# Will this change to a Trainium2 kernel pass its check?

The kernel runs 3 model parts in a row (w2v, aftf, olmo1) on the 8 cores of one Trainium2 chip. It is written with Tile and Bass and kept as a source tree under src/, which a build step joins into one file. The check builds it, runs it in the instruction-level simulator with the race detector on, and compares the outputs with a reference. The source before the change passes.

## The change

~~~diff
--- a/src/aftf/load.py
+++ b/src/aftf/load.py
@@ -3,17 +3,19 @@
 def vectors(K):
     nc, i, s = K.nc, K.ins, K.A["vec2_b"]
     for name, c, n in (("g_a", GA, 8), ("b_a", BA, 8), ("b_q", BQ, 1), ("b_k", BK, 1), ("b_v", BV, 1), ("g_m", GM, 8), ("b_m", BM, 8)):
-        nc.scalar.dma_start(out=s[:, c : c + n], in_=i["aftf_" + name][:].rearrange("(p k) -> p k", k=n))
-    nc.scalar.dma_start(out=s[:, BUP : BUP + 4], in_=i["aftf_b_mup"][:].rearrange("(j p) -> p j", p=128), allow_slow_non_contiguous=True)
-    nc.gpsimd.tensor_copy(K.A["vec2"][:, 0:39], s[:, 0:39])
-    nc.scalar.dma_start(out=K.A["bkrow"][:, :], in_=i["aftf_b_k"][:].unsqueeze(0))
+        nc.sync.dma_start(out=s[:, c : c + n], in_=i["aftf_" + name][:].rearrange("(p k) -> p k", k=n))
+    nc.sync.dma_start(out=s[:, BUP : BUP + 4], in_=i["aftf_b_mup"][:].rearrange("(j p) -> p j", p=128), allow_slow_non_contiguous=True)
+    nc.sync.dma_start(out=K.A["bkrow"][:, :], in_=i["aftf_b_k"][:].unsqueeze(0))
+def cast(K):
+    K.nc.gpsimd.tensor_copy(K.A["vec2"][:, 0:39], K.A["vec2_b"][:, 0:39])
 def biases(K):
     nc, i = K.nc, K.ins
-    nc.scalar.dma_start(out=K.A["bo2"][:, :], in_=i["aftf_b_o"][:].unsqueeze(0).broadcast_to([64, 1024]))
-    nc.scalar.dma_start(out=K.A["bd2"][:, :], in_=i["aftf_b_mdown"][:].unsqueeze(0).broadcast_to([64, 1024]))
+    nc.sync.dma_start(out=K.A["bo2"][:, :], in_=i["aftf_b_o"][:].unsqueeze(0).broadcast_to([64, 1024]))
+    nc.sync.dma_start(out=K.A["bd2"][:, :], in_=i["aftf_b_mdown"][:].unsqueeze(0).broadcast_to([64, 1024]))
+def positions(K):
+    return [blocked(K, "pos", "aftf_pos")]
 def early(K):
     return [
-        blocked(K, "pos", "aftf_pos"),
         *(folded(K, f"w{n}2", "aftf_w_" + n) for n in "kvq"),
         folded(K, "wup2", "aftf_w_mup"),
         blocked(K, "wdn2", "aftf_w_mdown"),
--- a/src/aftf/mix.py
+++ b/src/aftf/mix.py
@@ -1,4 +1,5 @@
 from src.aftf.config import BQ, BV
+from src.aftf.near import columns
 from src.common.section import section
 from src.common.types import ACTF, ALU, AX
 def project(K, s, bank, w, bias_row=None):
@@ -21,8 +22,7 @@
     nc = K.nc
     s.pe.wait(ready)
     for r in range(4):
-        cols = slice(128 * r, 512)
-        step = nc.tensor.matmul(K.A.bank(bank)[:, cols], lhsT=src[:, r, :], rhs=K.A["nearT"][:, r, cols], start=r == 0, stop=r == 3, skip_group_check=True)
+        step = nc.tensor.matmul(K.A.bank(bank)[:, 128 * r : 512], lhsT=src[:, r, :], rhs=K.A["nearT"][:, columns(r)], start=r == 0, stop=r == 3, skip_group_check=True)
     return s.pe.tick(step)
 def run(K):
     nc, a = K.nc, K.A
--- a/src/aftf/near.py
+++ b/src/aftf/near.py
@@ -1,5 +1,8 @@
 from src.common.section import section
 from src.common.types import ACTF, ALU, AX
+def columns(r):
+    start = (0, 512, 896, 1152)[r]
+    return slice(start, start + 512 - 128 * r)
 def run(K):
     nc, a = K.nc, K.A
     pos, nearT, m = a["pos"], a["nearT"], a["negmax"]
@@ -18,7 +21,7 @@
             for t in range(r, 4):
                 step = nc.tensor.transpose(ps[:, 128 * t : 128 * t + 128], pos[:, t, 128 * r : 128 * r + 128], a["ident"][:, :])
             s.dve.wait(s.pe.tick(step))
-            emptied.append(s.dve.tick(nc.vector.tensor_copy(nearT[:, r, 128 * r : 512], ps[:, 128 * r : 512])))
+            emptied.append(s.dve.tick(nc.vector.tensor_copy(nearT[:, columns(r)], ps[:, 128 * r : 512])))
         s.last(s.pe, pos, a["ident"])
         s.last(s.act, m)
         s.last(s.dve, nearT, a.pair[2])
--- a/src/aftf/plan.py
+++ b/src/aftf/plan.py
@@ -2,7 +2,7 @@
 KB = 1024
 PLAN = {
     "pos": (42 * KB, (128, 4, 512), BF16, 0, 9),
-    "nearT": (16 * KB, (128, 4, 512), BF16, 6, 10),
+    "nearT": (156 * KB + 256, (128, 1280), BF16, 0, 10),
     "wq2": (22 * KB, (128, 8, 128), BF16, 0, 10),
     "wk2": (24 * KB, (128, 8, 128), BF16, 0, 10),
     "wv2": (20 * KB, (128, 8, 128), BF16, 0, 10),
@@ -10,7 +10,7 @@
     "wdn2": (34 * KB, (128, 4, 1024), BF16, 0, 14),
     "wo2": (70 * KB, (128, 8, 1024), BF16, 8, 12),
     "x1_s": (123 * KB + 512, (128, 8, 64), BF16, 8, 10),
-    "x1_d": (135 * KB, (128, 8, 512), BF16, 0, 10),
+    "x1_d": (135 * KB, (128, 8, 512), BF16, 7, 10),
     "heT": (62 * KB, (128, 512), BF16, 10, 10),
     "hvT": (63 * KB, (128, 512), BF16, 10, 10),
     "sig": (64 * KB, (128, 512), BF16, 10, 10),
@@ -30,9 +30,9 @@
     "bo2": (199 * KB, (64, 1024), BF16, 5, 8),
     "bd2": (201 * KB, (64, 1024), BF16, 5, 15),
     "vec2": (197 * KB + 160, (128, 40), F32, 0, 15),
-    "vec2_b": (198 * KB, (128, 40), BF16, 0, 5),
+    "vec2_b": (198 * KB, (128, 40), BF16, 0, 7),
     "stg2": (197 * KB + 512, (128, 3, 16), F32, 4, 15),
-    "negmax": (198 * KB + 512, (128, 8), F32, 5, 10),
+    "negmax": (198 * KB + 512, (128, 8), F32, 0, 10),
     "bkrow": (198 * KB + 128, (1, 128), BF16, 0, 10),
 }
 
--- a/src/common/arena.py
+++ b/src/common/arena.py
@@ -17,7 +17,7 @@
         check(plan)
         base = nc.lookup_mloc(slab).addr
         self.t = {n: nc.alloc_sbuf_tensor_at(n, list(s), t, offset=base + o) for n, (o, s, t, _, _) in plan.items()}
-        for name, shape in (("y0_root", [1280, 1024]), ("y1_root", [512, 1024]), ("y2_root", [256, 2048])):
+        for name, shape in (("y0_root", [1280, 1024]), ("y1_root", [512, 1024]), ("y2_root0", [128, 2048]), ("y2_root1", [128, 2048])):
             self.t[name] = nc.dram_tensor(name, shape, BF16)
         self.pair = [nc.alloc_psum_tensor(f"pair{i}", [128, 2, 512], F32) for i in range(PAIRS)]
     def __getitem__(self, name):
--- a/src/common/project.py
+++ b/src/common/project.py
@@ -1,16 +1,22 @@
 from src.common import norms
 from src.common.section import section
 from src.common.types import ALU
-def run(K, p):
-    nc, a = K.nc, K.A
-    mix, w, x, z, T = a[p.mix], a[p.w], a[p.x], a[p.z], p.T
-    sc = a[p.scratch][0:T, p.row, :]
+def matmuls(K, p):
+    nc, a, T = K.nc, K.A, p.T
+    mix, w = a[p.mix], a[p.w]
     with section(K, "project_" + p.x) as s:
         for half in range(2):
+            for r in range(8):
+                cols = slice(512 * half, 512 * half + 512)
+                mm = nc.tensor.matmul(a.bank(p.bank + half)[0:T, :], lhsT=mix[:, r, :], rhs=w[:, r, cols], start=r == 0, stop=r == 7)
+            s.pe.tick(mm)
+        s.last(s.pe, mix, w, a.pair[p.bank // 2])
+def norm(K, p):
+    nc, a, T = K.nc, K.A, p.T
+    x, z, sc = a[p.x], a[p.z], a[p.scratch][0:T, p.row, :]
+    with section(K, "norm_" + p.x) as s:
+        for half in range(2):
             ps, cols = a.bank(p.bank + half), slice(512 * half, 512 * half + 512)
-            for r in range(8):
-                mm = nc.tensor.matmul(ps[0:T, :], lhsT=mix[:, r, :], rhs=w[:, r, cols], start=r == 0, stop=r == 7)
-            s.dve.wait(s.pe.tick(mm))
             s.dve.wait(s.dve.tick(nc.vector.tensor_tensor(out=x[:, cols], in0=x[:, cols], in1=ps[0:T, :], op=ALU.add)))
             ready = s.dve.tick(nc.vector.bn_stats(out=sc[:, 2 + 6 * half : 8 + 6 * half], in_=x[:, cols]))
         ready = norms.rstd(s, nc, sc, p.eps, a["power"][0:T, 0:1], norms.mean_var(s, nc, sc, ready))
@@ -18,7 +24,6 @@
         ready = s.dve.tick(norms.normalize(nc, z[0:T, :], x[:, :], sc))
         s.pool.wait(ready)
         s.pool.tick(nc.gpsimd.tensor_tensor(out=x[:, :], in0=x[:, :], in1=a[p.after][0:T, :], op=ALU.add))
-        s.last(s.pe, mix, w)
         s.last(s.dve, z, a.pair[p.bank // 2])
         s.last(s.pool, x, a[p.scratch], a["power"], a[p.after])
 def columns(K, p):
--- a/src/common/stores.py
+++ b/src/common/stores.py
@@ -5,8 +5,8 @@
         return [(rows(dst, first, step, 32 * rank, 32), src[32 * h : 32 * h + 32, :]) for h, (first, step) in enumerate(stripes)]
     exchange.to_root(K, dst, parts)
 def send_columns(K, dst, src):
-    exchange.to_root(K, dst, lambda rank: [(dst[:, 256 * rank : 256 * rank + 256].rearrange("(i p) n -> p i n", i=2), src[:, :, :])])
-def store(K, out, src):
+    exchange.to_root(K, dst, lambda rank: [(dst[:, 256 * rank : 256 * rank + 256], src[:, :])])
+def store(K, out, src, row=0):
     with K.tc.If(K.rank == 0):
-        K.nc.sync.dma_start(out=K.outs[out][:, :], in_=src[:, :])
+        K.nc.sync.dma_start(out=K.outs[out][row : row + src.shape[0], :], in_=src[:, :])
 
--- a/src/olmo1/down.py
+++ b/src/olmo1/down.py
@@ -5,23 +5,19 @@
     nc.gpsimd.memset(f[:, :], 0.0)
     nc.gpsimd.affine_select(out=f[:, :], in_=f[:, :], pattern=[[-1, 224]], compare_op=ALU.not_equal, fill=1.0, base=96, channel_multiplier=1)
     nc.gpsimd.tensor_copy(b[:, :], f[:, :])
-def run(K):
+def run(K, i):
     nc, a = K.nc, K.A
-    sel, res, y, dn = a["sel"], a["res3"], a["y3"], [a[f"dn{q}"] for q in range(4)]
-    with section(K, "down_olmo1") as s:
-        hid = [a[f"hid3_d{q}"] for q in range(4)]
-        out = [a.bank(4 + 2 * i)[:, 0:256] for i in range(2)]
-        for i in range(2):
-            for r in range(4):
-                nc.tensor.matmul(out[i], lhsT=sel[:, 96 - 32 * r : 224 - 32 * r], rhs=res[:, 4 * i + r, :], start=r == 0, stop=False)
+    sel, res, y, out = a["sel"], a["res3"], a[f"y3_{i}"], a.bank(4 + 2 * i)[:, 0:256]
+    with section(K, f"down_olmo1_{i}") as s:
+        for r in range(4):
+            nc.tensor.matmul(out, lhsT=sel[:, 96 - 32 * r : 224 - 32 * r], rhs=res[:, 4 * i + r, :], start=r == 0, stop=False)
         for j in range(8):
-            for i in range(2):
-                for r in range(8):
-                    c = 256 * (j % 2) + 128 * i
-                    step = nc.tensor.matmul(out[i], lhsT=hid[j // 2][:, r, c : c + 128], rhs=dn[j // 2][:, r, j % 2, :], start=False, stop=j == 7 and r == 7)
-                if j == 7:
-                    s.dve.wait(s.pe.tick(step))
-                    s.dve.tick(nc.vector.tensor_copy(y[:, i, :], out[i]))
-        s.last(s.pe, *hid, sel, res, *dn)
-        s.last(s.dve, y, a.pair[2], a.pair[3])
+            hid, dn, c = a[f"hid3_d{j // 2}"], a[f"dn{j // 2}"], 256 * (j % 2) + 128 * i
+            for r in range(8):
+                step = nc.tensor.matmul(out, lhsT=hid[:, r, c : c + 128], rhs=dn[:, r, j % 2, :], start=False, stop=j == 7 and r == 7)
+            s.last(s.pe, hid, dn)
+        s.dve.wait(s.pe.tick(step))
+        s.dve.tick(nc.vector.tensor_copy(y[:, :], out))
+        s.last(s.pe, sel, res)
+        s.last(s.dve, y, a.pair[2 + i])
 
--- a/src/olmo1/load.py
+++ b/src/olmo1/load.py
@@ -1,7 +1,8 @@
 def vectors(K):
     nc, s = K.nc, K.A["vec3_b"]
-    nc.scalar.dma_start(out=s[:, :].rearrange("p (h k) -> p h k", h=2), in_=K.ins["olmo1_g_m"][:].rearrange("(h p k) -> p h k", h=2, k=8))
-    nc.gpsimd.tensor_copy(K.A["vec3"][:, :], s[:, :])
+    nc.sync.dma_start(out=s[:, :].rearrange("p (h k) -> p h k", h=2), in_=K.ins["olmo1_g_m"][:].rearrange("(h p k) -> p h k", h=2, k=8))
+def cast(K):
+    K.nc.gpsimd.tensor_copy(K.A["vec3"][:, :], K.A["vec3_b"][:, :])
 def gate_up(K, q):
     c, loads = slice(256 * q, 256 * q + 256), []
     for w, src in (("gate", "w_gate"), ("upw", "w_up")):
--- a/src/olmo1/plan.py
+++ b/src/olmo1/plan.py
@@ -3,8 +3,8 @@
 GATE_AT = (0, 46, 86, 70)
 DOWN_AT = (26, 34, 181, 143)
 PLAN = {
-    **{f"gate{i}": (GATE_AT[i] * KB, (128, 2, 8, 256), BF16, (8, 9, 12, 13)[i], 16) for i in range(4)},
-    **{f"upw{i}": (GATE_AT[i] * KB + 8 * KB, (128, 2, 8, 256), BF16, (8, 9, 12, 13)[i], 16) for i in range(4)},
+    **{f"gate{i}": (GATE_AT[i] * KB, (128, 2, 8, 256), BF16, (2, 2, 12, 13)[i], 16) for i in range(4)},
+    **{f"upw{i}": (GATE_AT[i] * KB + 8 * KB, (128, 2, 8, 256), BF16, (2, 2, 12, 13)[i], 16) for i in range(4)},
     **{f"dn{i}": (DOWN_AT[i] * KB, (128, 8, 2, 256), BF16, (15, 15, 14, 14)[i], 17) for i in range(4)},
     "z3_s": (67 * KB, (128, 16, 32), BF16, 15, 16),
     "z3_d": (135 * KB, (128, 8, 512), BF16, 11, 16),
@@ -15,7 +15,7 @@
     **{f"hid3_d{q}": ((102 + 8 * q) * KB, (128, 8, 512), BF16, 16, 17) for q in range(4)},
     "sg0": (178 * KB, (128, 256), F32, 16, 16),
     "sg1": (179 * KB, (128, 256), F32, 16, 16),
-    "y3": (177 * KB, (128, 2, 256), BF16, 17, 17),
+    **{f"y3_{i}": (177 * KB + 512 * i, (128, 256), BF16, 17, 17) for i in range(2)},
     "y2c": (16 * KB, (32, 8, 256), BF16, 15, 17),
     "vec3": (197 * KB + 320, (128, 16), F32, 0, 15),
     "vec3_b": (197 * KB + 384, (128, 16), BF16, 0, 5),
--- a/src/schedule.py
+++ b/src/schedule.py
@@ -22,94 +22,104 @@
             stages(K)
 def stages(K):
     a, load_ = K.A, K.stream.issue
-    A, B, (C, D) = GROUP["A"], GROUP["B"], aftf_groups.STRIPES
+    A, B, (C, D), P = GROUP["A"], GROUP["B"], aftf_groups.STRIPES, aftf_groups.PROJECT
     load_(K, "first", load.first(K))
     load.vectors(K)
     load.biases(K)
+    load_(K, "heads", aftf_load.positions(K) + load.heads(K))
     consts.make(K)
-    with exchange.round_of(K, 9, "h0_d0", "h0_d1", "mixA_d", "mixB_d", "hA_d", "hB_d", "pA_d0", "pA_d1", "x1_d"):
+    with exchange.round_of(K, 7, "h0_d0", "h0_d1", "mixA_d", "mixB_d", "hA_d", "pA_d0", "pA_d1"):
         w2v_enter.run(K, 0)
-        load.cast(K)
+        load.cast(K, 0, 16)
         for b in range(2):
             project.columns(K, w2v_enter.COLUMNS[b])
             gather_rows(K, f"h0_d{b}", f"h0_s{b}")
             if b == 0:
                 w2v_enter.run(K, 1)
+        load.cast(K, 16, 39)
         load.residual(K)
+        near.run(K)
         qkv.run(K, 0)
         qkv.run(K, 1, load.second(K) + aftf_load.early(K))
+        aftf_load.vectors(K)
+        olmo1_load.vectors(K)
+        aftf_load.biases(K)
         both = attend.Attend(K, (w2v.A, w2v.B))
         attend.steps(K, both, 12)
         scatter(K, "mixA_d", "mixA_s")
-        aftf_load.vectors(K)
-        olmo1_load.vectors(K)
-        aftf_load.biases(K)
-        attend.steps(K, both, 3)
-        project.run(K, A)
-        attend.steps(K, both, 2)
+        attend.steps(K, both, 4)
+        project.matmuls(K, A)
+        project.norm(K, A)
         project.columns(K, A)
         gather_rows(K, "hA_d", "hA_s")
-        attend.steps(K, both, 4)
-        mlp.run(K, A, range(4))
+        attend.steps(K, both, 5)
+        mlp.run(K, A, range(4), loads=olmo1_load.gate_up(K, 0) + olmo1_load.gate_up(K, 1))
         mlp.run(K, A, downs=range(4), beside=both)
         scatter(K, "pA_d0", "pA_s0")
         mlp.run(K, A, downs=range(4, 8))
         scatter(K, "pA_d1", "pA_s1")
         scatter(K, "mixB_d", "mixB_s")
-        near.run(K)
+        aftf_load.cast(K)
+        olmo1_load.cast(K)
+    with exchange.round_of(K, 5, "x1_d", "hB_d", "mix2_d", "h2_d0", "h2_d1"):
         finish.run(K, A)
         enter.run(K, a["yA"])
-        load_(K, "olmo1_0", olmo1_load.gate_up(K, 0))
-        project.run(K, B)
+        project.matmuls(K, B)
         project.columns(K, aftf_groups.ENTER)
         gather_rows(K, "x1_d", "x1_s")
+        project.norm(K, B)
         project.columns(K, B)
         gather_rows(K, "hB_d", "hB_s")
         load_(K, "aftf_late", aftf_load.late(K))
-    mix.run(K)
-    mlp.run(K, B, range(4), loads=olmo1_load.gate_up(K, 1))
-    with exchange.round_of(K, 11, "y0_root", "mix2_d", "h2_d0", "h2_d1", "p2_0_d0", "p2_0_d1", "p2_1_d0", "p2_1_d1", "pB_d0", "pB_d1", "z3_d"):
+        mix.run(K)
         scatter(K, "mix2_d", "mix2_s")
-        mlp.run(K, B, downs=(0, 1, 2, 3))
-        project.run(K, aftf_groups.PROJECT)
-        mlp.run(K, B, downs=(4, 5))
+        mlp.run(K, B, range(3))
+        project.matmuls(K, P)
+        project.norm(K, P)
+        mlp.run(K, B, (3,))
         for p in (C, D):
             project.columns(K, p)
             gather_rows(K, p.hd, p.h)
-        mlp.run(K, B, downs=(6, 7))
-        mlp.run(K, C, range(4), range(4), loads=olmo1_load.gate_up(K, 2) + olmo1_load.gate_up(K, 3))
+        mlp.run(K, B, downs=(0, 1, 2, 3))
+    with exchange.round_of(K, 8, "y0_root", "p2_0_d0", "p2_0_d1", "p2_1_d0", "p2_1_d1", "pB_d0", "pB_d1", "z3_d"):
+        mlp.run(K, C, range(4), range(4), loads=olmo1_load.gate_up(K, 3))
         scatter(K, "p2_0_d0", "p2_0_s0")
         mlp.run(K, C, downs=range(4, 8))
         scatter(K, "p2_0_d1", "p2_0_s1")
         mlp.run(K, D, range(4))
         finish.run(K, C)
         olmo1_enter.run(K, a["y2"])
-        mlp.run(K, D, downs=range(2))
+        mlp.run(K, B, downs=(4, 5))
         olmo1_enter.columns(K)
         exchange.gather(K, a["z3_d"][:, :, :], a["z3_s"][:, :, :].rearrange("p c t -> p (c t)"))
+        mlp.run(K, B, downs=(6, 7), loads=olmo1_load.gate_up(K, 2))
         scatter(K, "pB_d0", "pB_s0")
         scatter(K, "pB_d1", "pB_s1")
-        mlp.run(K, D, downs=range(2, 8))
+        mlp.run(K, D, downs=range(8))
         scatter(K, "p2_1_d0", "p2_1_s0")
         scatter(K, "p2_1_d1", "p2_1_s1")
         stores.send_stripes(K, a["y0_root"], w2v.A.stripes, a["yA"])
+        gateup.quarter(K, 0)
         finish.run(K, B)
         finish.run(K, D)
-    with exchange.round_of(K, 8, "y0_root", "y1_root", "res3", "hid3_d0", "hid3_d1", "hid3_d2", "hid3_d3", "y2_root"):
+    with exchange.round_of(K, 9, "y0_root", "y1_root", "res3", "hid3_d0", "hid3_d1", "hid3_d2", "hid3_d3", "y2_root0", "y2_root1"):
         scatter(K, "res3", "y2c")
         down.selector(K)
         load_(K, "olmo1_4", olmo1_load.down(K, 0) + olmo1_load.down(K, 1) + olmo1_load.down(K, 2) + olmo1_load.down(K, 3))
         for q in range(4):
-            gateup.quarter(K, q)
+            if q:
+                gateup.quarter(K, q)
             exchange.gather(K, a[f"hid3_d{q}"][:, :, :], a[f"hid3_s{q}"][:, :, :].rearrange("p j t -> p (j t)"))
-            if q == 0:
+            if q == 1:
                 stores.send_stripes(K, a["y0_root"], w2v.B.stripes, a["yB"])
                 stores.send_stripes(K, a["y1_root"], ((0, 1), (256, 1)), a["y2"])
         stores.store(K, 0, a["y0_root"])
         stores.store(K, 1, a["y1_root"])
-        down.run(K)
-        stores.send_columns(K, a["y2_root"], a["y3"])
-    stores.store(K, 2, a["y2_root"])
+        for i in range(2):
+            down.run(K, i)
+            stores.send_columns(K, a[f"y2_root{i}"], a[f"y3_{i}"])
+    for i in range(2):
+        stores.store(K, 2, a[f"y2_root{i}"], 128 * i)
 def gather_rows(K, dst, src):
     exchange.gather(K, K.A[dst][:, :, :], K.A[src][:, :, :].rearrange("p k t -> p (k t)"))
 def scatter(K, dst, src):
--- a/src/w2v/load.py
+++ b/src/w2v/load.py
@@ -13,16 +13,18 @@
         t = K.A[f"x{g.name}b"]
         for h, (start, step) in enumerate(g.stripes):
             out.append((t, t[32 * h : 32 * h + 32, :], rows(x, start, step, K.rank * 32, 32)))
-    return out + [folded(K, f"w{n}1", "w2v_w_" + n) for n in "vkq"]
+    return out
+def heads(K):
+    return [folded(K, f"w{n}1", "w2v_w_" + n) for n in "vkq"]
 def second(K):
     return [blocked(K, "wo1", "w2v_w_o"), folded(K, "wup1", "w2v_w_up"), blocked(K, "wdn1", "w2v_w_down")]
 def vectors(K):
     nc, i, s = K.nc, K.ins, K.A["vec1_b"]
-    for name, c, n in (("g_a", GA, 8), ("b_a", BA, 8), ("b_q", BQ, 1), ("b_k", BK, 1), ("b_v", BV, 1), ("g_m", GM, 8), ("b_m", BM, 8)):
+    for name, c, n in (("g_a", GA, 8), ("b_a", BA, 8), ("b_v", BV, 1), ("b_k", BK, 1), ("b_q", BQ, 1), ("g_m", GM, 8), ("b_m", BM, 8)):
         nc.scalar.dma_start(out=s[:, c : c + n], in_=i["w2v_" + name][:].rearrange("(p k) -> p k", k=n))
     nc.scalar.dma_start(out=s[:, BUP : BUP + 4], in_=i["w2v_b_up"][:].rearrange("(j p) -> p j", p=128), allow_slow_non_contiguous=True)
-def cast(K):
-    K.nc.gpsimd.tensor_copy(K.A["vec1"][:, 0:39], K.A["vec1_b"][:, 0:39])
+def cast(K, c0, c1):
+    K.nc.gpsimd.tensor_copy(K.A["vec1"][:, c0:c1], K.A["vec1_b"][:, c0:c1])
 def biases(K):
     nc, i, a = K.nc, K.ins, K.A
     nc.scalar.dma_start(out=a["bo1"][:, :], in_=i["w2v_b_o"][:].unsqueeze(0).broadcast_to([96, 1024]))
--- a/src/w2v/plan.py
+++ b/src/w2v/plan.py
@@ -1,22 +1,22 @@
 from src.common.types import BF16, F32
 KB = 1024
 PLAN = {
-    **{f"xe{b}": ((155 + 2 * b) * KB, (80, 1024), BF16, 0, 0) for b in range(2)},
-    **{f"h0_s{b}": (159 * KB + 1280 * b, (128, 8, 80), BF16, 0, 1) for b in range(2)},
+    **{f"xe{b}": ((46 + 2 * b) * KB, (80, 1024), BF16, 0, 0) for b in range(2)},
+    **{f"h0_s{b}": (50 * KB + 1280 * b, (128, 8, 80), BF16, 0, 1) for b in range(2)},
     **{f"h0_d{b}": (10 * KB * b, (128, 8, 640), BF16, 0, 1) for b in range(2)},
     "wq1": (121 * KB, (128, 8, 128), BF16, 0, 1),
     "wk1": (123 * KB, (128, 8, 128), BF16, 0, 1),
     "wv1": (125 * KB, (128, 8, 128), BF16, 0, 1),
     "vT": (190 * KB, (128, 640), BF16, 1, 1),
-    "qA": (46 * KB, (128, 512), BF16, 1, 6),
-    "qB": (47 * KB, (128, 768), BF16, 1, 6),
-    "kT": (48 * KB + 512, (128, 1280), BF16, 1, 6),
-    "v": (51 * KB, (128, 10, 128), BF16, 1, 6),
-    "p0": (54 * KB, (128, 640), BF16, 2, 6),
-    "p1": (54 * KB + 1280, (128, 640), BF16, 2, 6),
-    "p2": (54 * KB + 2560, (128, 640), BF16, 2, 6),
-    "p3": (54 * KB + 3840, (128, 640), BF16, 2, 6),
-    **{f"pT{i}": ((0, 181)[i // 2] * KB + 4480 * (i % 2), (128, 5, 448), BF16, 2, 6) for i in range(4)},
+    "qA": (135 * KB, (128, 512), BF16, 1, 6),
+    "qB": (136 * KB, (128, 768), BF16, 1, 6),
+    "kT": (137 * KB + 512, (128, 1280), BF16, 1, 6),
+    "v": (140 * KB, (128, 10, 128), BF16, 1, 6),
+    "p0": (142 * KB + 512, (128, 640), BF16, 2, 6),
+    "p1": (142 * KB + 1792, (128, 640), BF16, 2, 6),
+    "p2": (142 * KB + 3072, (128, 640), BF16, 2, 6),
+    "p3": (142 * KB + 4352, (128, 640), BF16, 2, 6),
+    **{f"pT{i}": ((181 * KB, 147 * KB + 512)[i // 2] + 4480 * (i % 2), (128, 5, 448), BF16, 2, 6) for i in range(4)},
     "wo1": (70 * KB, (128, 8, 1024), BF16, 0, 7),
     "wup1": (86 * KB, (128, 8, 512), BF16, 0, 9),
     "wdn1": (94 * KB, (128, 4, 1024), BF16, 0, 11),
@@ -31,8 +31,8 @@
     "hA_s": (121 * KB, (128, 8, 64), BF16, 4, 6),
     "hB_s": (122 * KB, (128, 8, 96), BF16, 7, 9),
     "hA_d": (127 * KB, (128, 8, 512), BF16, 0, 6),
-    "hB_d": (143 * KB, (128, 8, 768), BF16, 0, 9),
-    "hidA": (155 * KB, (128, 4, 512), BF16, 6, 6),
+    "hB_d": (143 * KB, (128, 8, 768), BF16, 7, 9),
+    "hidA": (159 * KB, (128, 4, 512), BF16, 6, 6),
     "hidB": (159 * KB, (128, 4, 768), BF16, 9, 11),
     **{f"pA_s{h}": (165 * KB + 4096 * h, (128, 8, 256), BF16, 6, 8) for h in range(2)},
     **{f"pA_d{h}": (173 * KB + 4096 * h, (128, 8, 256), BF16, 0, 8) for h in range(2)},
@@ -40,7 +40,7 @@
     **{f"pB_d{h}": (143 * KB + 6144 * h, (128, 8, 384), BF16, 11, 13) for h in range(2)},
     "yA": (193 * KB, (64, 1024), BF16, 8, 10),
     "yB": (195 * KB, (96, 1024), BF16, 13, 14),
-    "vec1_b": (199 * KB, (128, 40), BF16, 0, 0),
+    "vec1_b": (199 * KB, (128, 40), BF16, 0, 1),
     "vec1": (197 * KB, (128, 40), F32, 0, 13),
     "bo1": (66 * KB, (96, 1024), BF16, 0, 1),
     "bd1": (68 * KB, (96, 1024), BF16, 0, 13),
~~~

## Review

The diff changes three plans, splits exchange rounds in src/schedule.py and moves loads between queues. This read is to show the old order of sections and rounds, against which each moved load, gather and matmul can be compared.

~~~text
$ cat -n src/schedule.py | sed -n '1,80p'
1	from src.aftf import enter, mix, near
2	from src.aftf import groups as aftf_groups
3	from src.aftf import load as aftf_load
4	from src.aftf import plan as aftf_plan
5	from src.common import arena, consts, exchange, finish, mlp, project, stores
6	from src.common.context import Kernel
7	from src.olmo1 import down, gateup
8	from src.olmo1 import enter as olmo1_enter
9	from src.olmo1 import load as olmo1_load
10	from src.olmo1 import plan as olmo1_plan
11	from src.w2v import attend, load, qkv
12	from src.w2v import enter as w2v_enter
13	from src.w2v import config as w2v
14	from src.w2v import plan as w2v_plan
15	from src.w2v.groups import GROUP
16	PLAN = {**consts.PLAN, **w2v_plan.PLAN, **aftf_plan.PLAN, **olmo1_plan.PLAN}
17	def run(tc, ins, outs):
18	    nc = tc.nc
19	    with nc.sbuf_tensor("arena", [128, arena.SIZE // 4], arena.F32) as slab:
20	        K = Kernel(tc, ins, outs, arena.Arena(nc, slab, PLAN))
21	        with tc.manual_schedule():
22	            stages(K)
23	def stages(K):
24	    a, load_ = K.A, K.stream.issue
25	    A, B, (C, D) = GROUP["A"], GROUP["B"], aftf_groups.STRIPES
26	    load_(K, "first", load.first(K))
27	    load.vectors(K)
28	    load.biases(K)
29	    consts.make(K)
30	    with exchange.round_of(K, 9, "h0_d0", "h0_d1", "mixA_d", "mixB_d", "hA_d", "hB_d", "pA_d0", "pA_d1", "x1_d"):
31	        w2v_enter.run(K, 0)
32	        load.cast(K)
33	        for b in range(2):
34	            project.columns(K, w2v_enter.COLUMNS[b])
35	            gather_rows(K, f"h0_d{b}", f"h0_s{b}")
36	            if b == 0:
37	                w2v_enter.run(K, 1)
38	        load.residual(K)
39	        qkv.run(K, 0)
40	        qkv.run(K, 1, load.second(K) + aftf_load.early(K))
41	        both = attend.Attend(K, (w2v.A, w2v.B))
42	        attend.steps(K, both, 12)
43	        scatter(K, "mixA_d", "mixA_s")
44	        aftf_load.vectors(K)
45	        olmo1_load.vectors(K)
46	        aftf_load.biases(K)
47	        attend.steps(K, both, 3)
48	        project.run(K, A)
49	        attend.steps(K, both, 2)
50	        project.columns(K, A)
51	        gather_rows(K, "hA_d", "hA_s")
52	        attend.steps(K, both, 4)
53	        mlp.run(K, A, range(4))
54	        mlp.run(K, A, downs=range(4), beside=both)
55	        scatter(K, "pA_d0", "pA_s0")
56	        mlp.run(K, A, downs=range(4, 8))
57	        scatter(K, "pA_d1", "pA_s1")
58	        scatter(K, "mixB_d", "mixB_s")
59	        near.run(K)
60	        finish.run(K, A)
61	        enter.run(K, a["yA"])
62	        load_(K, "olmo1_0", olmo1_load.gate_up(K, 0))
63	        project.run(K, B)
64	        project.columns(K, aftf_groups.ENTER)
65	        gather_rows(K, "x1_d", "x1_s")
66	        project.columns(K, B)
67	        gather_rows(K, "hB_d", "hB_s")
68	        load_(K, "aftf_late", aftf_load.late(K))
69	    mix.run(K)
70	    mlp.run(K, B, range(4), loads=olmo1_load.gate_up(K, 1))
71	    with exchange.round_of(K, 11, "y0_root", "mix2_d", "h2_d0", "h2_d1", "p2_0_d0", "p2_0_d1", "p2_1_d0", "p2_1_d1", "pB_d0", "pB_d1", "z3_d"):
72	        scatter(K, "mix2_d", "mix2_s")
73	        mlp.run(K, B, downs=(0, 1, 2, 3))
74	        project.run(K, aftf_groups.PROJECT)
75	        mlp.run(K, B, downs=(4, 5))
76	        for p in (C, D):
77	            project.columns(K, p)
78	            gather_rows(K, p.hd, p.h)
79	        mlp.run(K, B, downs=(6, 7))
80	        mlp.run(K, C, range(4), range(4), loads=olmo1_load.gate_up(K, 2) + olmo1_load.gate_up(K, 3))
~~~

The w2v plan moves xe, h0_s, qA, qB, kT, v, p0 to p3, pT and hidA. This read is to show every other w2v tile's offset and lifetime, so that shared bytes can be worked out.

~~~text
$ cat -n src/w2v/plan.py | sed -n '1,51p'
1	from src.common.types import BF16, F32
2	KB = 1024
3	PLAN = {
4	    **{f"xe{b}": ((155 + 2 * b) * KB, (80, 1024), BF16, 0, 0) for b in range(2)},
5	    **{f"h0_s{b}": (159 * KB + 1280 * b, (128, 8, 80), BF16, 0, 1) for b in range(2)},
6	    **{f"h0_d{b}": (10 * KB * b, (128, 8, 640), BF16, 0, 1) for b in range(2)},
7	    "wq1": (121 * KB, (128, 8, 128), BF16, 0, 1),
8	    "wk1": (123 * KB, (128, 8, 128), BF16, 0, 1),
9	    "wv1": (125 * KB, (128, 8, 128), BF16, 0, 1),
10	    "vT": (190 * KB, (128, 640), BF16, 1, 1),
11	    "qA": (46 * KB, (128, 512), BF16, 1, 6),
12	    "qB": (47 * KB, (128, 768), BF16, 1, 6),
13	    "kT": (48 * KB + 512, (128, 1280), BF16, 1, 6),
14	    "v": (51 * KB, (128, 10, 128), BF16, 1, 6),
15	    "p0": (54 * KB, (128, 640), BF16, 2, 6),
16	    "p1": (54 * KB + 1280, (128, 640), BF16, 2, 6),
17	    "p2": (54 * KB + 2560, (128, 640), BF16, 2, 6),
18	    "p3": (54 * KB + 3840, (128, 640), BF16, 2, 6),
19	    **{f"pT{i}": ((0, 181)[i // 2] * KB + 4480 * (i % 2), (128, 5, 448), BF16, 2, 6) for i in range(4)},
20	    "wo1": (70 * KB, (128, 8, 1024), BF16, 0, 7),
21	    "wup1": (86 * KB, (128, 8, 512), BF16, 0, 9),
22	    "wdn1": (94 * KB, (128, 4, 1024), BF16, 0, 11),
23	    "xA": (102 * KB, (64, 1024), F32, 0, 8),
24	    "xB": (106 * KB, (96, 1024), F32, 0, 13),
25	    "xAb": (110 * KB, (64, 1024), BF16, 0, 1),
26	    "xBb": (112 * KB, (96, 1024), BF16, 0, 1),
27	    "mixA_s": (114 * KB, (128, 8, 64), BF16, 2, 4),
28	    "mixA_d": (115 * KB, (128, 8, 64), BF16, 0, 4),
29	    "mixB_s": (116 * KB, (128, 8, 96), BF16, 3, 7),
30	    "mixB_d": (117 * KB + 512, (128, 8, 96), BF16, 0, 7),
31	    "hA_s": (121 * KB, (128, 8, 64), BF16, 4, 6),
32	    "hB_s": (122 * KB, (128, 8, 96), BF16, 7, 9),
33	    "hA_d": (127 * KB, (128, 8, 512), BF16, 0, 6),
34	    "hB_d": (143 * KB, (128, 8, 768), BF16, 0, 9),
35	    "hidA": (155 * KB, (128, 4, 512), BF16, 6, 6),
36	    "hidB": (159 * KB, (128, 4, 768), BF16, 9, 11),
37	    **{f"pA_s{h}": (165 * KB + 4096 * h, (128, 8, 256), BF16, 6, 8) for h in range(2)},
38	    **{f"pA_d{h}": (173 * KB + 4096 * h, (128, 8, 256), BF16, 0, 8) for h in range(2)},
39	    **{f"pB_s{h}": (181 * KB + 6144 * h, (128, 8, 384), BF16, 11, 13) for h in range(2)},
40	    **{f"pB_d{h}": (143 * KB + 6144 * h, (128, 8, 384), BF16, 11, 13) for h in range(2)},
41	    "yA": (193 * KB, (64, 1024), BF16, 8, 10),
42	    "yB": (195 * KB, (96, 1024), BF16, 13, 14),
43	    "vec1_b": (199 * KB, (128, 40), BF16, 0, 0),
44	    "vec1": (197 * KB, (128, 40), F32, 0, 13),
45	    "bo1": (66 * KB, (96, 1024), BF16, 0, 1),
46	    "bd1": (68 * KB, (96, 1024), BF16, 0, 13),
47	    "st1": (62 * KB + 512, (128, 2, 16), F32, 0, 1),
48	    "stg1": (197 * KB + 768, (128, 2, 16), F32, 4, 13),
49	    "att1": (63 * KB, (128, 20, 4), F32, 2, 6),
50	    "zg": (64 * KB, (96, 1024), BF16, 4, 7),
51	}
~~~

The aftf plan moves nearT and lengthens negmax and vec2_b, and x1_d now begins at stage 7. Which tiles of this plan lie at the w2v tiles' new offsets?

~~~text
$ cat -n src/aftf/plan.py | sed -n '1,37p'
1	from src.common.types import BF16, F32
2	KB = 1024
3	PLAN = {
4	    "pos": (42 * KB, (128, 4, 512), BF16, 0, 9),
5	    "nearT": (16 * KB, (128, 4, 512), BF16, 6, 10),
6	    "wq2": (22 * KB, (128, 8, 128), BF16, 0, 10),
7	    "wk2": (24 * KB, (128, 8, 128), BF16, 0, 10),
8	    "wv2": (20 * KB, (128, 8, 128), BF16, 0, 10),
9	    "wup2": (26 * KB, (128, 8, 512), BF16, 0, 14),
10	    "wdn2": (34 * KB, (128, 4, 1024), BF16, 0, 14),
11	    "wo2": (70 * KB, (128, 8, 1024), BF16, 8, 12),
12	    "x1_s": (123 * KB + 512, (128, 8, 64), BF16, 8, 10),
13	    "x1_d": (135 * KB, (128, 8, 512), BF16, 0, 10),
14	    "heT": (62 * KB, (128, 512), BF16, 10, 10),
15	    "hvT": (63 * KB, (128, 512), BF16, 10, 10),
16	    "sig": (64 * KB, (128, 512), BF16, 10, 10),
17	    "heN": (65 * KB, (128, 4, 128), BF16, 10, 10),
18	    "hvN": (66 * KB, (128, 4, 128), BF16, 10, 10),
19	    "rden": (114 * KB, (128, 512), F32, 10, 10),
20	    "mix2_s": (119 * KB, (128, 8, 64), BF16, 10, 12),
21	    "mix2_d": (120 * KB, (128, 8, 64), BF16, 10, 12),
22	    "xC": (110 * KB, (64, 1024), F32, 8, 15),
23	    "zg2": (205 * KB, (64, 1024), BF16, 8, 15),
24	    **{f"h2_s{h}": (124 * KB + 512 + 512 * h, (128, 8, 32), BF16, 12, 14) for h in range(2)},
25	    **{f"h2_d{h}": ((127 + 4 * h) * KB, (128, 8, 256), BF16, 10, 14) for h in range(2)},
26	    **{f"hid2_{h}": ((155 + 2 * h) * KB, (128, 4, 256), BF16, 14, 14) for h in range(2)},
27	    **{f"p2_{h}_s{j}": ((165 + 4 * h + 2 * j) * KB, (128, 8, 128), BF16, 14, 15) for h in range(2) for j in range(2)},
28	    **{f"p2_{h}_d{j}": ((173 + 4 * h + 2 * j) * KB, (128, 8, 128), BF16, 10, 15) for h in range(2) for j in range(2)},
29	    "y2": (42 * KB, (64, 1024), BF16, 15, 17),
30	    "bo2": (199 * KB, (64, 1024), BF16, 5, 8),
31	    "bd2": (201 * KB, (64, 1024), BF16, 5, 15),
32	    "vec2": (197 * KB + 160, (128, 40), F32, 0, 15),
33	    "vec2_b": (198 * KB, (128, 40), BF16, 0, 5),
34	    "stg2": (197 * KB + 512, (128, 3, 16), F32, 4, 15),
35	    "negmax": (198 * KB + 512, (128, 8), F32, 5, 10),
36	    "bkrow": (198 * KB + 128, (1, 128), BF16, 0, 10),
37	}
~~~

The olmo1 plan gives gate0, gate1, upw0 and upw1 a start at stage 2. Which bytes do the olmo1 tiles take, and when?

~~~text
$ cat -n src/olmo1/plan.py | sed -n '1,22p'
1	from src.common.types import BF16, F32
2	KB = 1024
3	GATE_AT = (0, 46, 86, 70)
4	DOWN_AT = (26, 34, 181, 143)
5	PLAN = {
6	    **{f"gate{i}": (GATE_AT[i] * KB, (128, 2, 8, 256), BF16, (8, 9, 12, 13)[i], 16) for i in range(4)},
7	    **{f"upw{i}": (GATE_AT[i] * KB + 8 * KB, (128, 2, 8, 256), BF16, (8, 9, 12, 13)[i], 16) for i in range(4)},
8	    **{f"dn{i}": (DOWN_AT[i] * KB, (128, 8, 2, 256), BF16, (15, 15, 14, 14)[i], 17) for i in range(4)},
9	    "z3_s": (67 * KB, (128, 16, 32), BF16, 15, 16),
10	    "z3_d": (135 * KB, (128, 8, 512), BF16, 11, 16),
11	    "sel": (44 * KB, (32, 224), BF16, 14, 17),
12	    "sel_f": (45 * KB, (32, 224), F32, 14, 14),
13	    "res3": (20 * KB, (32, 8, 256), BF16, 16, 17),
14	    **{f"hid3_s{q}": ((173 + q) * KB, (128, 2, 256), BF16, 16, 17) for q in range(4)},
15	    **{f"hid3_d{q}": ((102 + 8 * q) * KB, (128, 8, 512), BF16, 16, 17) for q in range(4)},
16	    "sg0": (178 * KB, (128, 256), F32, 16, 16),
17	    "sg1": (179 * KB, (128, 256), F32, 16, 16),
18	    "y3": (177 * KB, (128, 2, 256), BF16, 17, 17),
19	    "y2c": (16 * KB, (32, 8, 256), BF16, 15, 17),
20	    "vec3": (197 * KB + 320, (128, 16), F32, 0, 15),
21	    "vec3_b": (197 * KB + 384, (128, 16), BF16, 0, 5),
22	}
~~~

Weights go through K.stream.issue and the loads argument of the sections. How does src/common/stream.py order a load with the previous holder of its bytes, and on which queue does it run?

~~~text
$ cat -n src/common/stream.py | sed -n '1,26p'
1	from src.common.section import section, whole
2	RING = 4
3	class Stream:
4	    def __init__(self, tc):
5	        self.ring = [tc.alloc_semaphore(f"load{i}") for i in range(RING)]
6	        self.turn = 0
7	    def put(self, K, s, loads, *marks):
8	        s.sp.wait(*marks)
9	        for tensor, dst, src in loads:
10	            sem = self.ring[self.turn % RING]
11	            n = s.loads.get(sem.num, 0)
12	            if self.turn >= RING:
13	                K.nc.sync.wait_ge(sem, n)
14	            s.loads[sem.num] = n + 16
15	            K.nc.sync.dma_start(out=dst, in_=src).then_inc(sem, 16)
16	            s.done.setdefault((sem, n + 16), []).append(whole(tensor))
17	            self.turn += 1
18	    def issue(self, K, name, loads):
19	        with section(K, "load_" + name) as s:
20	            self.put(K, s, loads)
21	def folded(K, name, src, k=8):
22	    t = K.A[name]
23	    return t, whole(t), K.ins[src][:, :].rearrange("(p k) n -> p k n", k=k)
24	def blocked(K, name, src):
25	    t = K.A[name]
26	    return t, whole(t), K.ins[src][:, :].rearrange("(k p) n -> p k n", p=128)
~~~

src/common/stream.py loads on the sync queue and leaves a done mark per load. src/schedule.py shows the old order. Which tiles does src/common/mlp.py take, and when does it start its loads?

~~~text
$ cat -n src/common/mlp.py | sed -n '1,58p'
1	from src.common.section import section
2	from src.common.types import ACTF
3	def chunks(T):
4	    n = 8 if 8 * T <= 512 else 4
5	    return [(r, n) for r in range(0, 8, n)]
6	class Banks:
7	    def __init__(self, K, s):
8	        self.K, self.s, self.i, self.emptied = K, s, 0, []
9	    def take(self, n):
10	        self.s.pe.wait(*self.emptied[-2:-1] if self.i > 1 else ())
11	        self.i += 1
12	        return self.K.A.bank(6 + (self.i - 1) % 2)[:, 0:n]
13	    def give(self, mark):
14	        self.emptied.append(mark)
15	        return mark
16	def up(K, s, p, banks, tiles):
17	    nc, a, T = K.nc, K.A, p.T
18	    h, w, hid = a[p.hd], a[p.wup], a[p.hid]
19	    for j in tiles:
20	        for r0, nr in chunks(T):
21	            ps = banks.take(nr * T)
22	            for k in range(8):
23	                cols = h[:, r0 : r0 + nr, T * k : T * k + T]
24	                mm = nc.tensor.matmul(ps, lhsT=w[:, k, 128 * j : 128 * j + 128], rhs=cols, start=k == 0, stop=k == 7)
25	            s.act.wait(s.pe.tick(mm))
26	            b, out = a[p.vec][:, p.bup + j : p.bup + j + 1], hid[:, j, r0 * T : r0 * T + nr * T]
27	            s.last(s.pe, h, w)
28	            s.last(s.act, hid, a[p.vec], a.pair[3])
29	            banks.give(s.act.tick(nc.scalar.activation(out=out, in_=ps, func=ACTF.Gelu_apprx_tanh, bias=b)))
30	            yield
31	def down(K, s, p, banks, tiles):
32	    nc, a, T = K.nc, K.A, p.T
33	    w, hid = a[p.wdn], a[p.hid]
34	    s.pe.wait(*banks.emptied[-1:])
35	    for j in tiles:
36	        for r0, nr in chunks(T):
37	            ps = banks.take(nr * T)
38	            for k in range(4):
39	                mm = nc.tensor.matmul(ps, lhsT=w[:, k, 128 * j : 128 * j + 128], rhs=hid[:, k, r0 * T : r0 * T + nr * T], start=k == 0, stop=k == 3)
40	            e, copy = ((s.dve, nc.vector.tensor_copy), (s.act, nc.scalar.copy))[banks.i % 2]
41	            e.wait(s.pe.tick(mm))
42	            out = a[f"{p.ps}{j // 4}"]
43	            s.last(s.pe, w, hid)
44	            s.last(e, out, a.pair[3])
45	            banks.give(e.tick(copy(out[:, r0 : r0 + nr, T * (j % 4) : T * (j % 4) + T], ps.rearrange("p (s t) -> p s t", t=T))))
46	            yield
47	def run(K, p, ups=(), downs=(), beside=None, loads=()):
48	    a = K.A
49	    with section(K, f"mlp_{p.hid}_{len(ups)}{len(downs)}") as s:
50	        banks = Banks(K, s)
51	        if beside:
52	            beside.into(s)
53	        for other, steps in ((None, up(K, s, p, banks, ups)), (beside, down(K, s, p, banks, downs))):
54	            for _ in steps:
55	                if banks.i == 1:
56	                    K.stream.put(K, s, loads, (s.pe, 1))
57	                if other:
58	                    other.step()
~~~

By the plans read, sg0 at 178 KB and sg1 at 179 KB lie inside p2_1_d0 (177 to 179 KB) and p2_1_d1 (179 to 181 KB); quarter 0 now stands before finish.run(K, D). Which sg tile does a quarter write, and on which engine?

~~~text
$ cat -n src/olmo1/gateup.py | sed -n '1,22p'
1	from src.common.section import section
2	from src.common.types import ACTF, ALU
3	def quarter(K, q):
4	    nc, a = K.nc, K.A
5	    z, hid = a["z3_d"], a[f"hid3_s{q}"]
6	    names = (f"gate{q}", f"upw{q}")
7	    with section(K, f"gateup{q}") as s:
8	        for j in range(2):
9	            ps, sg = a.pair[(2 * q + j) % 4], a[f"sg{j}"]
10	            for i, w in enumerate(names):
11	                for c in range(16):
12	                    lhsT = a[w][:, c // 8, c % 8, 128 * j : 128 * j + 128]
13	                    step = nc.tensor.matmul(ps[:, i, 0:256], lhsT=lhsT, rhs=z[:, :, 32 * c : 32 * c + 32], start=c == 0, stop=c == 15)
14	                full = s.pe.tick(step)
15	                if i == 0:
16	                    s.act.wait(full)
17	                    ready = s.act.tick(nc.scalar.activation(out=sg[:, :], in_=ps[:, 0, 0:256], func=ACTF.Silu))
18	            s.dve.wait(full, ready)
19	            done = s.dve.tick(nc.vector.tensor_tensor(out=hid[:, j, :], in0=sg[:, :], in1=ps[:, 1, 0:256], op=ALU.mult))
20	            s.free(done, a.pair[(2 * q + j) % 4], sg)
21	        s.last(s.pe, z, *(a[w] for w in names))
22	        s.last(s.dve, hid)
~~~

The other side of sg0 and sg1 over p2_1_d0 and p2_1_d1 is finish.run(K, D). Which tiles and banks does finish read, and in which order?

~~~text
$ cat -n src/common/finish.py | sed -n '1,16p'
1	from src.common.section import section
2	from src.common.types import ALU
3	def run(K, p):
4	    nc, a, T = K.nc, K.A, p.T
5	    x, y, rows = a[p.x], a[p.y], slice(p.at, p.at + T)
6	    with section(K, "finish_" + p.y) as s:
7	        for half in range(2):
8	            ps, cols = a.bank(p.bank + half), slice(512 * half, 512 * half + 512)
9	            pd = a[f"{p.pd}{half}"]
10	            for j in range(4):
11	                for r in range(8):
12	                    mm = nc.tensor.matmul(ps[rows, 128 * j : 128 * j + 128], lhsT=pd[:, r, T * j : T * j + T], rhs=a["ident"][:, :], start=r == 0, stop=r == 7)
13	            s.dve.wait(s.pe.tick(mm))
14	            s.dve.tick(nc.vector.tensor_tensor(out=y[rows, cols], in0=x[rows, cols], in1=ps[rows, :], op=ALU.add))
15	            s.last(s.pe, pd, a["ident"])
16	        s.last(s.dve, x, y, a.pair[p.bank // 2])
~~~

finish takes its tile names from a group. Which pd prefix do the groups C and D name?

~~~text
$ cat -n src/aftf/groups.py | sed -n '1,10p'
1	from types import SimpleNamespace
2	from src.aftf.config import BA, BM, BUP, EPS, GA, GM, MINE
3	ENTER = SimpleNamespace(T=MINE, at=0, z="zg2", h="x1_s", vec="vec2", gain=GA, bias=BA, bank=0)
4	PROJECT = SimpleNamespace(T=MINE, mix="mix2_d", w="wo2", x="xC", z="zg2", scratch="stg2", row=1, eps=EPS, after="bd2", bank=0)
5	def stripe(h):
6	    return SimpleNamespace(
7	        T=32, at=32 * h, z="zg2", h=f"h2_s{h}", vec="vec2", gain=GM, bias=BM, bank=2 * h, hd=f"h2_d{h}", wup="wup2", hid=f"hid2_{h}", bup=BUP,
8	        wdn="wdn2", ps=f"p2_{h}_s", pd=f"p2_{h}_d", x="xC", y="y2",
9	    )
10	STRIPES = (stripe(0), stripe(1))
~~~

gate_up 2 now loads upw2 (94 to 102 KB) beside downs 6 and 7 of B. Which wdn tile does the w2v group B name?

~~~text
$ cat -n src/w2v/groups.py | sed -n '1,10p'
1	from types import SimpleNamespace
2	from src.w2v.config import A, B, EPS
3	from src.w2v.load import BM, BUP, GM
4	def names(g, bank):
5	    n = g.name
6	    return SimpleNamespace(
7	        T=g.mine, mix=f"mix{n}_d", w="wo1", x="x" + n, z="zg", h=f"h{n}_s", scratch="stg1", row="AB".index(n), vec="vec1", gain=GM, bias=BM, eps=EPS,
8	        after="bd1", bank=bank, hd=f"h{n}_d", wup="wup1", hid="hid" + n, bup=BUP, wdn="wdn1", ps=f"p{n}_s", pd=f"p{n}_d", y="y" + n, at=0,
9	    )
10	GROUP = {"A": names(A, 0), "B": names(B, 0)}
~~~

Two overlaps stand: quarter 0 writes sg0 and sg1 over p2_1_d before finish.run(K, D); gate_up 2 loads upw2 (94 to 102 KB) beside downs 6 and 7 of B, which read wdn1 (94 to 102 KB). What do the docs say of tile_critical bodies and alloc_sbuf_tensor_at aliases?

~~~text
$ grep -rnE '[Rr]ace detect|race_detect|[Uu]ninitialized|stale|another tensor|overlapping (tensor|address)|alloc_sbuf_tensor_at|tile_critical\(' docs
(library or docs, not printed)
~~~

The docs grep pointed to docs/trainium-docs/programming-models/02-tile.md lines 118 to 160 on bodies and aliases. Does Tile order a load and a matmul inside one body, and aliases between two bodies?

~~~text
$ cat -n docs/trainium-docs/programming-models/02-tile.md | sed -n '116,166p'
(library or docs, not printed)
~~~

For a tile_critical section with done=, the page lines show that Tile keeps accesses to aliases (tensors given common bytes by alloc_sbuf_tensor_at under unlike names) in order at a body's edges, and leaves the order among a body's own instructions to the kernel. Is the open pair, upw2 loads beside reads of wdn1 in one mlp body, the failure that the check reports?

## Verdict

1. The change moves tiles, splits project and rounds, and attaches olmo1_load.gate_up(K, 2) to mlp.run(K, B, downs=(6, 7)).
2. Closed: nearT ends at 158 KB + 768 and begins where pT3 ends, 156 KB + 256.
3. Heaviest risk: upw2 lies at 86 + 8 = 94 KB, 8 KB wide; wdn1 lies at 94 KB, 8 KB wide. Before, gate_up 2 was put in C's section, after B's downs 6 and 7; Tile orders such aliases at section edges.
4. Now both are in one body, among whose own instructions Tile puts no waits. src/common/mlp.py line 56 makes SP wait for PE tick 1. B has T = 96, so two downs make four pieces; the last three read wdn1 after tick 1. The four ring waits begin at zero, and no PE wait names a load. Nothing orders these SBUF accesses: a data race.
5. Second fault: gateup.quarter(K, 0) writes sg0 (178 KB) and sg1 (179 KB) over p2_1_d0 and p2_1_d1 (177 to 181 KB) before finish.run(K, D) reads them. Tile likely orders these aliases; this fault comes later than step 4.
6. Open: full order of the sync queue, and the semaphores' counts beyond the Tile page. These open points are weighed as less likely.

Forecast: data race.

## The check

~~~text
tile_stack_w2v_aftf_olmo1.py: 35 modules, 1055 lines
E   concourse.bass_interp.WorkerRaceCondition: Worker process crashed during simulation: 1 (exit code 1), 2 (exit code 1), 3 (exit code 1), 4 (exit code 1), 5 (exit code 1), 6 (exit code 1), 7 (exit code 1), 8 (exit code 1)
E   Worker 1 raised bass_rust.RaceCondition: Single-core race (core 0)
E   WRITE(timed_kernel/upw2_203) without proper synchronization with prior op READ(timed_kernel/wdn1_122) which is PE instruction #862, but this WRITE is only synchronized with PE instructions through #861. The current op is SDMA packets on HWDGE queue of SP (qSPDynamicHW) engines 0,1,2,3,4,5,6,7,8,9,10,11,12,13,14,15 (#48 on engine 0).
E   Prior Instruction I-2153 :  PE Matmult out=[dt.float32@pair3_set+512:[[1024, 128], [1, 384]]] in=[dt.bfloat16@timed_kernel/hidB_136_set+384:[[3072, 128], [1, 384]], dt.bfloat16@timed_kernel/wdn1_122_set+768:[[4096, 128], [1, 128]]] start_tensor_calc=True stop_tensor_calc=False tile_size=(128, 128) tile_position=(0, 0)  layer=timed_kernel/mlp_hidB_02
E   Current Instruction I-2150 :  SP DMACopy wait:S[load0]>=144 out=[dt.bfloat16@timed_kernel/upw2_203_set:[[4096, 128], [256, 8], [1, 256]]] in=[dt.bfloat16@olmo1_w_up_set+512:[[1024, 1024], [1, 1], [1, 256]]] queue=qSPDynamicHW mode=Copy oob_is_err=True cce_op=AluOpType.bypass single_packet=False ant_dge_precooked=False  update:S[load0]+=16 layer=timed_kernel/mlp_hidB_02
E   Prior READ AP: PhysicalAccessPattern(ap=[[4096, 128], [1, 128]], offset=768, dtype=dt.bfloat16, dynamic_ap_info=None, memref='timed_kernel/wdn1_122', memsetref='timed_kernel/wdn1_122_set', shape_register=None, bass_ap=None)
E   Current WRITE AP: PhysicalAccessPattern(ap=[[4096, 128], [256, 8], [1, 256]], offset=0, dtype=dt.bfloat16, dynamic_ap_info=None, memref='timed_kernel/upw2_203', memsetref='timed_kernel/upw2_203_set', shape_register=None, bass_ap=None)
E   Shadow view of prior READ:701
E   Shadow view of current WRITE:1424
E   Prior Instruction Traceback:
E     File "test_sim_stack_w2v_aftf_olmo1.py", line 1161, in test_tile_stack_w2v_aftf_olmo1
E       _rtest()
E     File "test_sim_stack_w2v_aftf_olmo1.py", line 867, in test_tile_stack_w2v_aftf_olmo1
E       _ret = tile_stack_w2v_aftf_olmo1_kernel(tc, ins, outs)
E     File "src/main.py:6, in tile_stack_w2v_aftf_olmo1_kernel
E       schedule__run(tc, ins, outs)
E     File "src/schedule.py:22, in schedule__run
E       schedule__stages(K)
E     File "src/schedule.py:95, in schedule__stages
E       common_mlp__run(K, B, downs=(6, 7), loads=olmo1_load__gate_up(K, 2))
E     File "src/common/mlp.py:54, in common_mlp__run
E       for _ in steps:
E     File "src/common/mlp.py:39, in common_mlp__down
E       mm = nc.tensor.matmul(ps, lhsT=w[:, k, 128 * j : 128 * j + 128], rhs=hid[:, k, r0 * T : r0 * T + nr * T], start=k == 0, stop=k == 3)
E   Current Instruction Traceback:
E     File "test_sim_stack_w2v_aftf_olmo1.py", line 1161, in test_tile_stack_w2v_aftf_olmo1
E       _rtest()
E     File "test_sim_stack_w2v_aftf_olmo1.py", line 867, in test_tile_stack_w2v_aftf_olmo1
E       _ret = tile_stack_w2v_aftf_olmo1_kernel(tc, ins, outs)
E     File "src/main.py:6, in tile_stack_w2v_aftf_olmo1_kernel
E       schedule__run(tc, ins, outs)
E     File "src/schedule.py:22, in schedule__run
E       schedule__stages(K)
E     File "src/schedule.py:95, in schedule__stages
E       common_mlp__run(K, B, downs=(6, 7), loads=olmo1_load__gate_up(K, 2))
E     File "src/common/mlp.py:56, in common_mlp__run
E       K.stream.put(K, s, loads, (s.pe, 1))
E     File "src/common/stream.py:15, in put
E       K.nc.sync.dma_start(out=dst, in_=src).then_inc(sem, 16)
E   caused by RuntimeError: in instruction I-2150: OpDebugInfo(OpDebugInfoData { op_name: None, tensorizer_id: None, filename: Some("tile_stack_w2v_aftf_olmo1.py"), lineno: Some(59), bass_funcname: Some("common_stream__Stream.put"), kernel_name: Some("test_tile_stack_w2v_aftf_olmo1:timed_kernel/mlp_hidB_02"), 
E   (The other workers' errors are in this exception's `raised`, and on stderr.)
1 failed
~~~

## Finding the cause

The check raised the race of upw2 against wdn1 in the body mlp_hidB_02, as weighed in step 4. This grep is to show which bodies of the changed src/ carry loads and where quarter 0 stands against finish D, so that gate_up 2 can be put in a body that reads no byte from 86 to 102 KB.

~~~text
$ grep -rnE 'loads=|mlp\.run|gateup\.quarter|finish\.run|\bload_\(|p2_1' src/schedule.py
26:    load_(K, "first", load.first(K))
29:    load_(K, "heads", aftf_load.positions(K) + load.heads(K))
56:        mlp.run(K, A, range(4), loads=olmo1_load.gate_up(K, 0) + olmo1_load.gate_up(K, 1))
57:        mlp.run(K, A, downs=range(4), beside=both)
59:        mlp.run(K, A, downs=range(4, 8))
65:        finish.run(K, A)
73:        load_(K, "aftf_late", aftf_load.late(K))
76:        mlp.run(K, B, range(3))
79:        mlp.run(K, B, (3,))
83:        mlp.run(K, B, downs=(0, 1, 2, 3))
84:    with exchange.round_of(K, 8, "y0_root", "p2_0_d0", "p2_0_d1", "p2_1_d0", "p2_1_d1", "pB_d0", "pB_d1", "z3_d"):
85:        mlp.run(K, C, range(4), range(4), loads=olmo1_load.gate_up(K, 3))
87:        mlp.run(K, C, downs=range(4, 8))
89:        mlp.run(K, D, range(4))
90:        finish.run(K, C)
92:        mlp.run(K, B, downs=(4, 5))
95:        mlp.run(K, B, downs=(6, 7), loads=olmo1_load.gate_up(K, 2))
98:        mlp.run(K, D, downs=range(8))
99:        scatter(K, "p2_1_d0", "p2_1_s0")
100:        scatter(K, "p2_1_d1", "p2_1_s1")
102:        gateup.quarter(K, 0)
103:        finish.run(K, B)
104:        finish.run(K, D)
108:        load_(K, "olmo1_4", olmo1_load.down(K, 0) + olmo1_load.down(K, 1) + olmo1_load.down(K, 2) + olmo1_load.down(K, 3))
111:                gateup.quarter(K, q)
~~~

sg0 and sg1 still lie over p2_1_d0 and p2_1_d1 with quarter 0 ahead of finish D. Which tiles in the changed plans begin between 155 and 181 KB, and does one of them live at stage 14 or later between 159 and 161 KB?

~~~text
$ grep -rnE '\(?\(?1[4-8][0-9] ?[*+]|DOWN_AT|GATE_AT|KB.*1[5-7][0-9]' src
src/olmo1/plan.py:3:GATE_AT = (0, 46, 86, 70)
src/olmo1/plan.py:4:DOWN_AT = (26, 34, 181, 143)
src/olmo1/plan.py:6:    **{f"gate{i}": (GATE_AT[i] * KB, (128, 2, 8, 256), BF16, (2, 2, 12, 13)[i], 16) for i in range(4)},
src/olmo1/plan.py:7:    **{f"upw{i}": (GATE_AT[i] * KB + 8 * KB, (128, 2, 8, 256), BF16, (2, 2, 12, 13)[i], 16) for i in range(4)},
src/olmo1/plan.py:8:    **{f"dn{i}": (DOWN_AT[i] * KB, (128, 8, 2, 256), BF16, (15, 15, 14, 14)[i], 17) for i in range(4)},
src/olmo1/plan.py:14:    **{f"hid3_s{q}": ((173 + q) * KB, (128, 2, 256), BF16, 16, 17) for q in range(4)},
src/olmo1/plan.py:16:    "sg0": (178 * KB, (128, 256), F32, 16, 16),
src/olmo1/plan.py:17:    "sg1": (179 * KB, (128, 256), F32, 16, 16),
src/olmo1/plan.py:18:    **{f"y3_{i}": (177 * KB + 512 * i, (128, 256), BF16, 17, 17) for i in range(2)},
src/aftf/plan.py:5:    "nearT": (156 * KB + 256, (128, 1280), BF16, 0, 10),
src/aftf/plan.py:26:    **{f"hid2_{h}": ((155 + 2 * h) * KB, (128, 4, 256), BF16, 14, 14) for h in range(2)},
src/aftf/plan.py:27:    **{f"p2_{h}_s{j}": ((165 + 4 * h + 2 * j) * KB, (128, 8, 128), BF16, 14, 15) for h in range(2) for j in range(2)},
src/aftf/plan.py:28:    **{f"p2_{h}_d{j}": ((173 + 4 * h + 2 * j) * KB, (128, 8, 128), BF16, 10, 15) for h in range(2) for j in range(2)},
src/aftf/plan.py:32:    "vec2": (197 * KB + 160, (128, 40), F32, 0, 15),
src/w2v/plan.py:14:    "v": (140 * KB, (128, 10, 128), BF16, 1, 6),
src/w2v/plan.py:15:    "p0": (142 * KB + 512, (128, 640), BF16, 2, 6),
src/w2v/plan.py:16:    "p1": (142 * KB + 1792, (128, 640), BF16, 2, 6),
src/w2v/plan.py:17:    "p2": (142 * KB + 3072, (128, 640), BF16, 2, 6),
src/w2v/plan.py:18:    "p3": (142 * KB + 4352, (128, 640), BF16, 2, 6),
src/w2v/plan.py:19:    **{f"pT{i}": ((181 * KB, 147 * KB + 512)[i // 2] + 4480 * (i % 2), (128, 5, 448), BF16, 2, 6) for i in range(4)},
src/w2v/plan.py:34:    "hB_d": (143 * KB, (128, 8, 768), BF16, 7, 9),
src/w2v/plan.py:35:    "hidA": (159 * KB, (128, 4, 512), BF16, 6, 6),
src/w2v/plan.py:36:    "hidB": (159 * KB, (128, 4, 768), BF16, 9, 11),
src/w2v/plan.py:37:    **{f"pA_s{h}": (165 * KB + 4096 * h, (128, 8, 256), BF16, 6, 8) for h in range(2)},
src/w2v/plan.py:38:    **{f"pA_d{h}": (173 * KB + 4096 * h, (128, 8, 256), BF16, 0, 8) for h in range(2)},
src/w2v/plan.py:39:    **{f"pB_s{h}": (181 * KB + 6144 * h, (128, 8, 384), BF16, 11, 13) for h in range(2)},
src/w2v/plan.py:40:    **{f"pB_d{h}": (143 * KB + 6144 * h, (128, 8, 384), BF16, 11, 13) for h in range(2)},
~~~

The schedule grep shows loads at lines 26, 29, 56, 73, 85, 95 and 108, and D's downs at line 98, which read wdn2 at 34 to 42 KB. The plans read show hidA and hidB at 159 KB, ending at stages 6 and 11, and no later tile there. Does the kernel pass with gate_up 2 in D's body and the sg tiles at 159 and 160 KB?

The message names a write of upw2 unordered with PE instruction #862, a read of wdn1, in mlp_hidB_02. Line 95 of src/schedule.py, new in the change, hands gate_up 2 to the body of B's downs 6 and 7. upw2 and wdn1 both fill 94 to 102 KB. src/common/mlp.py line 56 lets SP go after PE tick 1, and the later three pieces still read wdn1; Tile puts no wait among the instructions of one body. D's downs read wdn2, so the load belongs there, where the section edge orders it behind B. A second fault of the change should be cured too: line 102 runs quarter 0 before finish.run(K, D) at line 104, so sg0 and sg1 overwrite p2_1_d0 and p2_1_d1. The free bytes at 159 KB keep quarter 0 early.

~~~diff
--- a/src/olmo1/plan.py
+++ b/src/olmo1/plan.py
@@ -13,8 +13,8 @@
     "res3": (20 * KB, (32, 8, 256), BF16, 16, 17),
     **{f"hid3_s{q}": ((173 + q) * KB, (128, 2, 256), BF16, 16, 17) for q in range(4)},
     **{f"hid3_d{q}": ((102 + 8 * q) * KB, (128, 8, 512), BF16, 16, 17) for q in range(4)},
-    "sg0": (178 * KB, (128, 256), F32, 16, 16),
-    "sg1": (179 * KB, (128, 256), F32, 16, 16),
+    "sg0": (159 * KB, (128, 256), F32, 15, 16),
+    "sg1": (160 * KB, (128, 256), F32, 15, 16),
     **{f"y3_{i}": (177 * KB + 512 * i, (128, 256), BF16, 17, 17) for i in range(2)},
     "y2c": (16 * KB, (32, 8, 256), BF16, 15, 17),
     "vec3": (197 * KB + 320, (128, 16), F32, 0, 15),
--- a/src/schedule.py
+++ b/src/schedule.py
@@ -92,10 +92,10 @@
         mlp.run(K, B, downs=(4, 5))
         olmo1_enter.columns(K)
         exchange.gather(K, a["z3_d"][:, :, :], a["z3_s"][:, :, :].rearrange("p c t -> p (c t)"))
-        mlp.run(K, B, downs=(6, 7), loads=olmo1_load.gate_up(K, 2))
+        mlp.run(K, B, downs=(6, 7))
         scatter(K, "pB_d0", "pB_s0")
         scatter(K, "pB_d1", "pB_s1")
-        mlp.run(K, D, downs=range(8))
+        mlp.run(K, D, downs=range(8), loads=olmo1_load.gate_up(K, 2))
         scatter(K, "p2_1_d0", "p2_1_s0")
         scatter(K, "p2_1_d1", "p2_1_s1")
         stores.send_stripes(K, a["y0_root"], w2v.A.stripes, a["yA"])
~~~

The kernel likely passes: the load of gate2 and upw2 starts behind the last read of wup1 and wdn1 at the section edge, and quarter 0 no longer touches the bytes that finish D reads. If another fault remains, it likely shows as a later race or wrong values.

~~~text
tile_stack_w2v_aftf_olmo1.py: 35 modules, 1055 lines
Relative error of output 0 in the simulator: 3.563e-03
Relative error of output 1 in the simulator: 4.766e-03
Relative error of output 2 in the simulator: 5.773e-03
1 passed
~~~

The fix was run again with one part left out at a time (lines of the changed kernel):
- src/olmo1/plan.py:16: needed; without it: E   concourse.bass_interp.WorkerFailure: Worker process crashed during simulation: 1 (exit code 1), 2 (exit code 1), 3 (exit code 1), 5 (exit code 1), 6 (exit code 1), 7 (exit code 1), 8 (exit code 1)
- src/schedule.py:95: needed; without it: E   concourse.bass_interp.WorkerRaceCondition: Worker process crashed during simulation: 1 (exit code 1), 2 (exit code 1), 3 (exit code 1), 4 (exit code 1), 5 (exit code 1), 6 (exit code 1), 7 (exit c
- src/schedule.py:98: needed; without it: E   concourse.bass_interp.WorkerFailure: Worker process crashed during simulation: 1 (exit code 1), 2 (exit code 1), 3 (exit code 1), 4 (exit code 1), 5 (exit code 1), 6 (exit code 1), 7 (exit code 1)

## Why

The change hands gate_up(K, 2) to the body of B's downs 6 and 7 (src/schedule.py line 95). upw2 and wdn1 both occupy 94 to 102 KB, and src/common/mlp.py line 56 makes SP wait for PE tick 1, although later matmuls of that body still read wdn1. The check raised RaceCondition on this pair, in mlp_hidB_02. The passing patch moves the load to D's downs; without the edit of line 95, WorkerRaceCondition came back.

That patch also moved sg0 and sg1, which overlapped p2_1_d0 and p2_1_d1 while quarter 0 preceded finish.run(K, D). Without the edit of src/olmo1/plan.py line 16, the run ended in WorkerFailure; the printed line names no cause.

Loading upw2 over wdn1 failed in a body whose remaining matmuls read wdn1, and held in a later body whose matmuls read other weights.

Read before the verdict: src/schedule.py:1-80, src/w2v/plan.py:1-51, src/aftf/plan.py:1-37, src/olmo1/plan.py:1-22, src/common/stream.py:1-26, src/common/mlp.py:1-58, src/olmo1/gateup.py:1-22, src/common/finish.py:1-16, src/aftf/groups.py:1-10, src/w2v/groups.py:1-10, docs/trainium-docs/programming-models/02-tile.md:116-166.
